# Will this change to a Trainium2 kernel pass its check?

The kernel runs 3 model parts in a row (unet, mamba780, pythia1b) on the 8 cores of one Trainium2 chip. It is written with Tile and Bass and kept as a source tree under src/, which a build step joins into one file. The check builds it, runs it in the instruction-level simulator with the race detector on, and compares the outputs with a reference. The source before the change passes.

## The change

~~~diff
--- a/src/mamba/output.py
+++ b/src/mamba/output.py
@@ -1,8 +1,10 @@
 from src.common.exchange import to_all
 from src.common.kernel import ALU, AXIS, BF
 from src.common.roots import by_act
+from src.common.stream import loaded
 from src.common.turn import columns, turn
 from src.mamba.config import EPS, INNER, LAST
+from src.mamba.plan import L_O
 def residual_rows(k, bank_a, bank_b):
     s, a = k.sb, k.act
     wide, fold, x = bank_a[:].bitcast(BF), bank_b[:].bitcast(BF), s["xrow"]
@@ -24,7 +26,7 @@
     a.copy(s["xres"][:].rearrange("p c t -> p (c t)"), turned).then_inc(k.sem("mo.x"), 1)
 def partial24(k, bank):
     s, pe, a, p = k.sb, k.pe, k.act, k.pool
-    pe.wait_ge(k.sem("w.mo"), 16 * 3)
+    pe.wait_ge(*loaded(k, L_O))
     pe.wait_ge(k.sem("mg.t"), 1)
     for m in range(3):
         for n in range(3):
--- a/src/mamba/plan.py
+++ b/src/mamba/plan.py
@@ -31,8 +31,8 @@
 PLAN += pack("UG", 12288, [("pb2", (P, CH), BF)])
 PLAN += pack("MA", 16992, [("rxs", (96, 3, 512), BF), ("vald3", (P, MINE), BF)])
 FIRST = UNET_LOADS
-L_U, L_UX, L_BC, L_BCX, L_Z, L_ZX, L_KP = range(FIRST, FIRST + 7)
-LOADS = FIRST + 7
+L_U, L_UX, L_BC, L_BCX, L_KP, L_Z, L_ZX, L_O = range(FIRST, FIRST + 8)
+LOADS = FIRST + 8
 def _rows(dst, src):
     by = src.rearrange("(r q) n -> r q n", q=160)
     return [(dst[:, 0:8], src.rearrange("(r q) n -> q r n", q=160)[0:128])] + [(dst[:, 8 + h], by[:, 128 + h : 160 : 2]) for h in range(2)]
@@ -45,13 +45,13 @@
     out = []
     for dst, src in ((wub[:, :, U:BC], mine), (wub[:, :, BC:WIDTH], w["u"][:, 3072:3328]), (k.sb["wz"], w["z"])):
         out += [_rows(dst, src[0:1280]), _extra(dst, src)]
-    return out
+    return out[:4], out[4:]
 def dt_loads(k):
     dst, src = k.sb["wdt"], k.ins["mamba780_w_dt"]
     return _rows(dst, src[0:1280]) + _extra(dst, src)
 def output_loads(k):
     by = k.ins["mamba780_w_o"].rearrange("(m p) n -> p m n", p=128)
-    return [(k.sb["wor"][:, m], by[:, m]) for m in range(3)]
+    return [[(k.sb["wor"][:, m], by[:, m]) for m in range(3)]]
 def vectors(k):
     s, ins = k.sb, {x: k.ins[f"mamba780_{x}"] for x in ("g_a", "taps", "dt_bias", "a_log", "skip", "g_o")}
     g, r = ins["g_a"], s["mvrow"]
--- a/src/pythia/plan.py
+++ b/src/pythia/plan.py
@@ -17,7 +17,7 @@
     ("upb", (P, UP, TOK), F32), ("hid", (P, UP, TOK), BF), ("eye8", (P, 128), BF)])
 PLAN += pack("MA", 0, [("rv", (P, 8, 2 * TOK), F32), ("po", (P, CHUNKS, TOK), F32), ("ysl", (P, 2, TOK), F32),
                           ("y2s", (TOK, HEAD), BF), ("smx", (TOK, 4), F32)])
-L_VP, L_UP0, L_UP1, L_DN0, L_PO, L_DN1 = range(MAMBA_LOADS, MAMBA_LOADS + 6)
+L_VP, L_UP0, L_UP1, L_PO, L_DN0, L_DN1 = range(MAMBA_LOADS, MAMBA_LOADS + 6)
 def _thirds(dst, src, cuts):
     return [(dst[:, a:b], src[:, a:b]) for a, b in zip(cuts, cuts[1:])]
 def _rows(x):
--- a/src/pythia/prep.py
+++ b/src/pythia/prep.py
@@ -27,12 +27,12 @@
     v.wait_ge(dv, 3)
     v.scalar_tensor_tensor(rot[:, 0:32], eye[0:64, 32:64], sin[0:64], rot[:, 0:32], ALU.mult, ALU.add).then_inc(dv, 1)
     v.scalar_tensor_tensor(rot[:, 32:64], eye[0:64, 0:32], sin[0:64], rot[:, 32:64], ALU.mult, ALU.add).then_inc(dv, 1)
-def keys(k, banks, spare):
+def keys(k, groups, banks, spare):
     s, pe, a, kp, ka = k.sb, k.pe, k.act, k.sem("pk.pe"), k.sem("pk.ac")
     pe.wait_ge(ring(k, L_KP), TURN * (L_KP // RING + 1))
-    for g in range(6):
+    for g in groups:
         m, b0, bank = g // 3, 8 * (g % 3), banks[g % 2][:].bitcast(BF)
-        if g >= 2:
+        if g - groups[0] >= 2:
             pe.wait_ge(ka, g - 1)
         for i in range(8):
             mm = pe.transpose(bank[:, 128 * i : 128 * i + 128], s["kp"][:, b0 + i, 128 * m : 128 * m + 128], s["eye_bf"][:])
--- a/src/schedule.py
+++ b/src/schedule.py
@@ -25,7 +25,6 @@
     conv.block1(k)
     load.late_dmas(k)
     after_gather(k, 0, k.act)
-    stream.issue_by(k.act, k.sem("w.mo"), mamba.output_loads(k))
     prep.dmas(k)
     warm(k, 27, k.ps[7])
     conv.convolve1(k)
@@ -42,29 +41,27 @@
     stream.issue_by(k.pool, k.sem("w.qkv"), pythia.attention(k, "q"))
     conv.block3(k)
     after_gather(k, 2, k.sp)
-    stream.issue(k, mamba.L_U, mamba.loads(k))
-    stream.issue(k, pythia.L_KP, pythia.early(k))
+    first, later = mamba.loads(k)
+    stream.issue(k, mamba.L_U, first + pythia.early(k) + later)
     after_gather(k, 2, k.pool)
     stream.issue_by(k.pool, k.sem("w.dt"), mamba.dt_loads(k))
-    stream.issue_by(k.pool, k.sem("w.qkv"), pythia.attention(k, "v"))
     prep.columns(k, k.ps[7])
     prep.diagonals(k)
     warm(k, 24, k.ps[5])
     attention.run(k, p_prep.dmas)
     conv.send(k, 3, "gB")
+    k.pe.wait_ge(k.sem("un.h"), 8)
+    p_prep.keys(k, range(0, 3), (k.ps[4], k.ps[5]), k.ps[7])
     prep.gains(k)
-    k.pe.wait_ge(k.sem("un.h"), 8)
-    warm(k, 14, k.ps[5])
+    warm(k, 3, k.ps[7])
     output.project(k)
     prep.late_gains(k)
-    p_prep.columns(k, k.ps[5])
-    p_prep.keys(k, (k.ps[0], k.ps[1]), k.ps[7])
+    p_prep.columns(k, k.ps[6])
+    p_prep.keys(k, range(3, 6), (k.ps[0], k.ps[1]), k.ps[7])
 def mamba_stream(k, y0):
     after_gather(k, 4, k.sp)
-    stream.issue(k, pythia.L_VP, pythia.values(k) + pythia.up(k, 0) + pythia.up(k, 1))
+    stream.issue(k, mamba.L_O, mamba.output_loads(k) + pythia.values(k) + pythia.up(k, 0) + pythia.up(k, 1))
     output.own_rows(k, y0)
-    k.sp.wait_ge(k.sem("mj.pe"), 8)
-    stream.issue(k, pythia.L_DN0, pythia.down(k, 0))
 def mamba_layer(k, y0):
     b = k.ps
     k.pe.wait_ge(k.sem("pk.ac"), 6)
@@ -98,7 +95,7 @@
     k.pool.wait_ge(k.sem("mj.pe"), 6)
     rows.residual(k)
     output.send_rows(k, y0)
-    stream.issue_by(k.pool, k.sem("w.qkv"), pythia.attention(k, "k"))
+    stream.issue_by(k.pool, k.sem("w.qkv"), pythia.attention(k, "kv"))
     rows.repeat(k)
     k.pe.wait_ge(k.sem("mf.ac"), 16)
     ssd.link(k, b[7])
@@ -151,7 +148,7 @@
     b = k.ps
     k.sp.wait_ge(k.sem("mj.pe"), 11)
     k.sp.wait_ge(k.sem("mg.r24"), 64)
-    stream.issue(k, pythia.L_PO, pythia.out(k) + pythia.down(k, 1))
+    stream.issue(k, pythia.L_PO, pythia.out(k) + pythia.down(k, 0) + pythia.down(k, 1))
     k.pe.wait_ge(k.sem("mg.t"), 4)
     m_output.sum24(k, b[6])
     rows.partial_pe(k, 2, b[2], (k.sem("mo.x"), 4))
~~~

## Review

The change reorders stream loads, splits keys in two and moves the output weights onto the ring. First question: in what order does src/schedule.py issue the streams, waits and key transposes?

~~~text
$ cat -n src/schedule.py | sed -n '1,80p'
1	from concourse import mybir
2	from src.common import arena, stream
3	from src.common.exchange import GAIN, PIECES, arrival, on_rank0_wait, sends_done
4	from src.common.kernel import BF
5	from src.common.warm import warm
6	from src.common.tables import EXP, GELU, SILU, SQRT, load_table
7	from src.mamba import conv as m_conv, decay, gate, norm, output as m_output, plan as mamba, prep, proj, rows, ssd
8	from src.pythia import attention as p_attention, ffn, norm as p_norm, output as p_output, plan as pythia, prep as p_prep, qkv as p_qkv
9	from src.unet import attention, conv, load, output, plan as unet
10	from src.unet.config import TAPS
11	def after_sends(k, n, *engs):
12	    for eng in engs:
13	        eng.wait_ge(k.sem(f"agl{n}"), PIECES)
14	def after_gather(k, n, *engs):
15	    for eng in engs:
16	        eng.wait_ge(arrival(k, n, "B"), 16 * (n // 2 + 1))
17	def unet_layer(k):
18	    load.dmas(k)
19	    stream.issue(k, unet.L_C1, unet.taps(k, 1, TAPS[:2]))
20	    q, key = unet.query_key(k, "q"), unet.query_key(k, "k")
21	    load.turn(k)
22	    prep.columns_begin(k)
23	    rows.squares_begin(k)
24	    prep.masks(k)
25	    conv.block1(k)
26	    load.late_dmas(k)
27	    after_gather(k, 0, k.act)
28	    stream.issue_by(k.act, k.sem("w.mo"), mamba.output_loads(k))
29	    prep.dmas(k)
30	    warm(k, 27, k.ps[7])
31	    conv.convolve1(k)
32	    after_gather(k, 0, k.sp)
33	    stream.issue(k, unet.L_C2, unet.taps(k, 2, TAPS) + q[:1])
34	    conv.block2(k)
35	    after_sends(k, 1, k.sp, k.act)
36	    stream.issue(k, unet.L_K, key[:1] + q[1:] + key[1:])
37	    stream.issue_by(k.act, k.sem("w.v"), unet.value(k))
38	    stream.issue_by(k.act, k.sem("w.o"), unet.out(k))
39	    warm(k, 25, k.ps[0])
40	    conv.convolve2(k)
41	    after_sends(k, 1, k.pool)
42	    stream.issue_by(k.pool, k.sem("w.qkv"), pythia.attention(k, "q"))
43	    conv.block3(k)
44	    after_gather(k, 2, k.sp)
45	    stream.issue(k, mamba.L_U, mamba.loads(k))
46	    stream.issue(k, pythia.L_KP, pythia.early(k))
47	    after_gather(k, 2, k.pool)
48	    stream.issue_by(k.pool, k.sem("w.dt"), mamba.dt_loads(k))
49	    stream.issue_by(k.pool, k.sem("w.qkv"), pythia.attention(k, "v"))
50	    prep.columns(k, k.ps[7])
51	    prep.diagonals(k)
52	    warm(k, 24, k.ps[5])
53	    attention.run(k, p_prep.dmas)
54	    conv.send(k, 3, "gB")
55	    prep.gains(k)
56	    k.pe.wait_ge(k.sem("un.h"), 8)
57	    warm(k, 14, k.ps[5])
58	    output.project(k)
59	    prep.late_gains(k)
60	    p_prep.columns(k, k.ps[5])
61	    p_prep.keys(k, (k.ps[0], k.ps[1]), k.ps[7])
62	def mamba_stream(k, y0):
63	    after_gather(k, 4, k.sp)
64	    stream.issue(k, pythia.L_VP, pythia.values(k) + pythia.up(k, 0) + pythia.up(k, 1))
65	    output.own_rows(k, y0)
66	    k.sp.wait_ge(k.sem("mj.pe"), 8)
67	    stream.issue(k, pythia.L_DN0, pythia.down(k, 0))
68	def mamba_layer(k, y0):
69	    b = k.ps
70	    k.pe.wait_ge(k.sem("pk.ac"), 6)
71	    norm.squares(k)
72	    output.turn_rows(k, b[5])
73	    def aside(k):
74	        proj.dt(k, b[0])
75	        norm.sums(k, b[7])
76	    proj.first(k, (b[3], b[1], b[2]), aside)
77	    decay.steps(k, b[0])
78	    norm.spread(k, b[6])
79	    decay.cumulate(k, b[0])
80	    decay.fades(k, 0, b[7], "mn.dv", 1)
~~~

Lines 44 to 67 show the old order: U, BC and Z loads on the ring, then KP, then VP and the up loads, with DN0 behind mj.pe 8. Next question: in what order do the remaining layers run?

~~~text
$ cat -n src/schedule.py | sed -n '80,159p'
80	    decay.fades(k, 0, b[7], "mn.dv", 1)
81	    decay.fades(k, 1, b[0], "md.dv", 8)
82	    decay.fades(k, 2, b[6], "mn.dv", 2)
83	    m_conv.pad(k)
84	    for x in (0, 1, 2):
85	        m_conv.scale(k, x)
86	    decay.fades(k, 3, b[7], "mf.ac", 4)
87	    decay.fades(k, 4, b[0], "mf.ac", 8)
88	    decay.factors(k)
89	    load_table(k, SILU)
90	    proj.channels(k, b[4], 128)
91	    for x in (0, 1):
92	        m_conv.taps(k, x)
93	        m_conv.activate(k, x)
94	    m_conv.scale(k, 3)
95	    k.pe.wait_ge(k.sem("un.y"), 4)
96	    proj.channels(k, b[5], 256)
97	    m_conv.scale(k, 4)
98	    k.pool.wait_ge(k.sem("mj.pe"), 6)
99	    rows.residual(k)
100	    output.send_rows(k, y0)
101	    stream.issue_by(k.pool, k.sem("w.qkv"), pythia.attention(k, "k"))
102	    rows.repeat(k)
103	    k.pe.wait_ge(k.sem("mf.ac"), 16)
104	    ssd.link(k, b[7])
105	    for x in (2, 3, 4):
106	        m_conv.taps(k, x)
107	        m_conv.activate(k, x)
108	    ssd.turn(k)
109	    ssd.values(k)
110	    proj.gate(k, b[6], 2, "mf.ac", 12)
111	    gate.silu(k, 2, b[6])
112	    ssd.late_values(k, 1)
113	    ssd.state(k, 2, b[0])
114	    ssd.state_copy(k, 2, b[0])
115	    ssd.inside(k, 2, b[1])
116	    ssd.late_values(k, 0)
117	    ssd.carried_pe(k, 2, b[2])
118	    ssd.carried_dve(k, 2, b[2])
119	    ssd.state(k, 1, b[3])
120	    ssd.inside(k, 1, b[5])
121	    ssd.inside(k, 0, b[4])
122	    gate.gate(k, 2, b[1])
123	    ssd.state_copy(k, 1, b[3])
124	    rows.spread(k, 0, b[2], (k.sem("ms.dv"), 11))
125	    gate.turn(k, 2, b[6])
126	    m_output.partial24(k, b[7])
127	    ssd.carried_pe(k, 1, b[0])
128	    k.pe.wait_ge(k.sem("mg.dv"), 1)
129	    k.pe.wait_ge(k.sem("mr.rx"), 1)
130	    m_output.residual_rows(k, b[1], b[2])
131	    proj.gate(k, b[3], 1, "ms.dv", 12)
132	    gate.silu(k, 1, b[3])
133	    ssd.carried_dve(k, 1, b[0])
134	    gate.gate(k, 1, b[5])
135	    m_output.residual_turn(k, b[2])
136	    proj.gate(k, b[6], 0, "mg.t", 2)
137	    gate.silu(k, 0, b[6])
138	    gate.turn(k, 1, b[3])
139	    gate.gate(k, 0, b[4])
140	    rows.spread(k, 1, b[7], (k.sem("mo.p24"), 1))
141	    rows.spread(k, 2, b[1], (k.sem("mo.x"), 3))
142	    rows.partial_pe(k, 0, b[0], (k.sem("ms.dv"), 13))
143	    rows.copy(k, 0, b[0])
144	    gate.turn(k, 0, b[6])
145	    load_table(k, SQRT)
146	    rows.squares_send(k)
147	    rows.partial_pe(k, 1, b[7], (k.sem("mr.rx"), 2))
148	    rows.copy(k, 1, b[7])
149	    p_prep.gains(k)
150	def pythia_layer(k, y1):
151	    b = k.ps
152	    k.sp.wait_ge(k.sem("mj.pe"), 11)
153	    k.sp.wait_ge(k.sem("mg.r24"), 64)
154	    stream.issue(k, pythia.L_PO, pythia.out(k) + pythia.down(k, 1))
155	    k.pe.wait_ge(k.sem("mg.t"), 4)
156	    m_output.sum24(k, b[6])
157	    rows.partial_pe(k, 2, b[2], (k.sem("mo.x"), 4))
158	    rows.copy(k, 2, b[2])
159	    rows.partial_pe(k, 3, b[5], (k.sem("mg.dv"), 2))
~~~

Question: how does src/common/stream.py count ring loads and what does loaded return?

~~~text
$ cat -n src/common/stream.py | sed -n '1,60p'
1	RING = 8
2	TURN = 48
3	def ring(k, i):
4	    return k.sem(f"w{i % RING}")
5	def loaded(k, i):
6	    return ring(k, i), TURN * (i // RING + 1)
7	def issue(k, first, loads):
8	    for i, parts in enumerate(loads, first):
9	        assert len(parts) == 3
10	        if i >= RING:
11	            k.sp.wait_ge(ring(k, i), TURN * (i // RING))
12	        for dst, src in parts:
13	            k.sp.dma_start(out=dst, in_=src).then_inc(ring(k, i), 16)
14	def issue_by(eng, sem, parts):
15	    for dst, src in parts:
16	        eng.dma_start(out=dst, in_=src).then_inc(sem, 16)
~~~

The schedule lines to 80 name mamba.loads without its body. Question: which tiles lie where in src/mamba/plan.py and how many DMAs does each load group hold?

~~~text
$ cat -n src/mamba/plan.py | sed -n '1,75p'
1	from concourse import bass
2	from src.common.arena import pack
3	from src.common.kernel import BF, F32, P
4	from src.mamba.config import BC, CH, CHUNKS, EXTRA, HEADS, LAST, MINE, ROWS, U, WIDTH
5	from src.unet.plan import LOADS as UNET_LOADS
6	KC = CHUNKS + EXTRA
7	PLAN = pack("CONST", 4096, [("tri", (P, 128), F32), ("ones_f", (P, 128), F32), ("mask4", (P, 512), BF), ("mask_f", (P, 512), F32)])
8	PLAN += pack("MW", 0, [("wub", (P, KC, WIDTH), BF), ("wz", (P, KC, MINE), BF), ("wdt", (P, KC, HEADS), BF)])
9	PLAN += pack("CONST", 1632, [("tri_bf", (P, 128), BF), ("dah", (P, 18), BF), ("dal", (P, 18), BF), ("gT24", (P, 3, 32), BF)])
10	PLAN += pack("MO", 0, [("wor", (P, 3, CH), BF)])
11	PLAN += pack("UG", 0, [("rx", (ROWS, 3, CH), BF), ("r24", (96, 2, CH), BF), ("link", (P, 384), BF), ("put2", (P, 2, 128), BF), ("pb", (P, 2, CH), BF),
12	                       ("ssg24", (LAST, 8), F32), ("ssr", (96, 8, 3), F32)])
13	PLAN += pack("UG", 9216, [("yb", (P, 3, 512), BF)])
14	PLAN += pack("UG", 15360, [("p24", (96, 512), BF)])
15	PLAN += pack("MA", 7680, [("rb", (P, 3, CH), BF)])
16	PLAN += pack("UA", 6400, [
17	    ("E", (P, 18, 128), BF), ("vald", (P, 3, MINE), BF), ("vald2", (P, 2, MINE), BF), ("S1", (P, MINE), BF), ("S2", (P, MINE), BF),
18	    ("ysum", (P, 2, MINE), F32)])
19	PLAN += pack("UA", 19456, [("wcol", (P, 10), BF), ("pick", (P, 80), BF)])
20	PLAN += pack("UA", 2560, [("xrow", (LAST, CH), BF), ("xres", (P, 12, LAST), BF)])
21	PLAN += pack("MA", 0, [("sq", (P, CHUNKS, 384), BF)])
22	PLAN += pack("MA", 0, [("sz", (P, 3, MINE), BF), ("mg", (P, 3, MINE), BF), ("gT", (P, 3, 384), BF), ("sqj", (P, MINE), BF)])
23	PLAN += pack("MA", 7680, [("Rb", (P, 384), F32), ("uS", (P, 5, 392), BF), ("valT", (P, 3, 384), BF), ("putT", (P, 384), BF), ("getT", (P, 384), BF)])
24	PLAN += pack("MA", 16992, [
25	    ("dg", (P, 20, 128), BF), ("dskip", (P, 3, 128), BF), ("mvrow", (17, 128), BF), ("trow", (4, 640), BF), ("brow3", (1, 18), BF),
26	    ("gcol", (P, 17), F32), ("tapc", (P, 20), F32), ("b18", (P, 18), F32), ("skc", (P, 3), F32), ("rst", (P, 3), F32),
27	    ("dx", (P, 18), F32), ("dl", (P, 18), F32), ("dt", (P, 18), F32), ("da", (P, 18), F32), ("na", (P, 6), F32), ("nrl", (P, 18), F32),
28	    ("tot", (P, 18), F32), ("er", (P, 18), F32), ("de", (P, 18), F32), ("et", (P, 18), F32), ("ssq", (P, 3), F32),
29	    ("rs", (96, 3), F32), ("rs24", (24, 1), F32), ("pickx", (P, 80), F32),
30	    ("f2", (P, 12), F32), ("f3", (P, 6), F32)])
31	PLAN += pack("UG", 12288, [("pb2", (P, CH), BF)])
32	PLAN += pack("MA", 16992, [("rxs", (96, 3, 512), BF), ("vald3", (P, MINE), BF)])
33	FIRST = UNET_LOADS
34	L_U, L_UX, L_BC, L_BCX, L_Z, L_ZX, L_KP = range(FIRST, FIRST + 7)
35	LOADS = FIRST + 7
36	def _rows(dst, src):
37	    by = src.rearrange("(r q) n -> r q n", q=160)
38	    return [(dst[:, 0:8], src.rearrange("(r q) n -> q r n", q=160)[0:128])] + [(dst[:, 8 + h], by[:, 128 + h : 160 : 2]) for h in range(2)]
39	def _extra(dst, src):
40	    last = src[1408:1440].rearrange("(c h) n -> c h n", h=2)
41	    return [(dst[:, 10], src[1280:1408]), (dst[0:96, 11], src[1440:1536]), (dst[0:16, 12:14], last)]
42	def loads(k):
43	    wub, w = k.sb["wub"], {x: k.ins[f"mamba780_w_{x}"] for x in "zu"}
44	    mine = w["u"][:, bass.ds(k.rank(k.sp) * MINE, MINE)]
45	    out = []
46	    for dst, src in ((wub[:, :, U:BC], mine), (wub[:, :, BC:WIDTH], w["u"][:, 3072:3328]), (k.sb["wz"], w["z"])):
47	        out += [_rows(dst, src[0:1280]), _extra(dst, src)]
48	    return out
49	def dt_loads(k):
50	    dst, src = k.sb["wdt"], k.ins["mamba780_w_dt"]
51	    return _rows(dst, src[0:1280]) + _extra(dst, src)
52	def output_loads(k):
53	    by = k.ins["mamba780_w_o"].rearrange("(m p) n -> p m n", p=128)
54	    return [(k.sb["wor"][:, m], by[:, m]) for m in range(3)]
55	def vectors(k):
56	    s, ins = k.sb, {x: k.ins[f"mamba780_{x}"] for x in ("g_a", "taps", "dt_bias", "a_log", "skip", "g_o")}
57	    g, r = ins["g_a"], s["mvrow"]
58	    by = g[0:1280].rearrange("(r q) -> r q", q=160)
59	    out = [(r[0:8, :], by[:, 0:128], False)]
60	    out += [(r[8 + h : 9 + h, :].rearrange("o (r c) -> o r c", r=8), by[:, 128 + h : 160 : 2].unsqueeze(0), True) for h in range(2)]
61	    out += [(r[10:11, :], g[1280:1408].unsqueeze(0), False), (r[11:12, 0:96], g[1440:1536].unsqueeze(0), False)]
62	    out += [(r[12 + h : 13 + h, 0:16], g[1408 + h : 1440 : 2].unsqueeze(0), True) for h in range(2)]
63	    out += [(r[14:17, :], ins["g_o"].rearrange("(m p) -> m p", p=128), False)]
64	    mine = ins["taps"][:, bass.ds(k.rank(k.act) * MINE, MINE)]
65	    out += [(s["trow"][:, 0:384], mine, False), (s["trow"][:, 384:640], ins["taps"][:, 3072:3328], False)]
66	    return out + [(s["brow3"][:, 6 * i : 6 * i + 6], ins[x].unsqueeze(0), False) for i, x in enumerate(("dt_bias", "a_log", "skip"))]
~~~

The schedule lines to 80 name Pythia loads without their bodies. Question: what does src/pythia/plan.py place and in what groups does it load?

~~~text
$ cat -n src/pythia/plan.py | sed -n '1,75p'
1	from src.common.arena import pack
2	from src.common.kernel import BF, F32, P
3	from src.mamba.plan import L_KP, LOADS as MAMBA_LOADS
4	from src.pythia.config import CHUNKS, HEAD, NROWS, OWN, TOK, UP
5	PLAN = pack("PK", 0, [("kT", (P, 2, TOK, 128), BF), ("pwq", (P, CHUNKS, HEAD), BF), ("pwk", (P, CHUNKS, HEAD), BF), ("pwv", (P, CHUNKS, HEAD), BF),
6	                      ("vp", (P, TOK, HEAD), BF)])
7	PLAN += pack("MA", 0, [("kp", (P, TOK, HEAD), BF)])
8	PLAN += pack("UW", 0, [("wup", (P, CHUNKS, 128 * UP), BF)])
9	PLAN += [("wdown", (P, UP, 2048), BF, "MW", 0), ("pwo", (P, 2, 2048), BF, "MW", 32768)]
10	PLAN += pack("SPARE", 3584, [("prow", (NROWS, 128), BF), ("pcol", (P, NROWS), F32), ("rot", (64, 64), BF)])
11	PLAN += pack("UA", 1280, [("y2row", (TOK, 2048), BF)])
12	PLAN += pack("UA", 6400, [
13	    ("xT", (P, CHUNKS, TOK), BF), ("ha", (P, CHUNKS, TOK), BF), ("hm", (P, CHUNKS, TOK), BF), ("pgain", (P, 4, CHUNKS, TOK), BF), ("pt1", (P, CHUNKS, TOK), BF),
14	    ("xf", (P, OWN, TOK), F32), ("xsq", (P, OWN, TOK), BF), ("xh", (P, OWN, TOK), BF), ("rsb", (P, TOK), F32), ("lnm", (P, TOK), F32), ("lnr", (P, TOK), F32),
15	    ("dgs", (TOK, TOK), F32), ("qk", (P, 2, 2, TOK), BF), ("vT", (P, 2, TOK), F32), ("prod", (P, 2, TOK), F32), ("sS", (P, TOK), F32),
16	    ("pe1", (TOK, 130), BF), ("pT", (P, TOK), BF), ("dg2", (TOK, 2, TOK), F32), ("rp", (P, 2, TOK), F32), ("mixT", (P, 2, TOK), BF),
17	    ("upb", (P, UP, TOK), F32), ("hid", (P, UP, TOK), BF), ("eye8", (P, 128), BF)])
18	PLAN += pack("MA", 0, [("rv", (P, 8, 2 * TOK), F32), ("po", (P, CHUNKS, TOK), F32), ("ysl", (P, 2, TOK), F32),
19	                          ("y2s", (TOK, HEAD), BF), ("smx", (TOK, 4), F32)])
20	L_VP, L_UP0, L_UP1, L_DN0, L_PO, L_DN1 = range(MAMBA_LOADS, MAMBA_LOADS + 6)
21	def _thirds(dst, src, cuts):
22	    return [(dst[:, a:b], src[:, a:b]) for a, b in zip(cuts, cuts[1:])]
23	def _rows(x):
24	    return x.rearrange("(k p) n -> p k n", p=128)
25	def early(k):
26	    past = k.ins["pythia1b_k_past"].rearrange("b o s e -> s (b o) e")
27	    return [_thirds(k.sb["kp"], past, (0, 8, 16, 24))]
28	def attention(k, names):
29	    return [(k.sb[f"pw{x}"][:], _rows(k.ins[f"pythia1b_w_{x}"])) for x in names]
30	def values(k):
31	    return [_thirds(k.sb["vp"], k.ins["pythia1b_v_past"].rearrange("b o s e -> s (b o) e"), (0, 8, 16, 24))]
32	def up(k, half):
33	    cuts = (0, 3, 6, 8) if half == 0 else (8, 11, 14, 16)
34	    return [_thirds(k.sb["wup"], _rows(k.ins["pythia1b_w_up"]), cuts)]
35	def down(k, half):
36	    cuts = (0, 2, 3, 4) if half == 0 else (4, 6, 7, 8)
37	    return [_thirds(k.sb["wdown"], _rows(k.ins["pythia1b_w_down"]), cuts)]
38	def out(k):
39	    o, w = _rows(k.ins["pythia1b_w_o"]), k.sb["pwo"]
40	    return [[(w[:, 0], o[:, 0]), (w[:, 1, 0:1024], o[:, 1, 0:1024]), (w[:, 1, 1024:2048], o[:, 1, 1024:2048])]]
~~~

Those lines showed eight ring semaphores, w0 to w7, each shared by loads whose numbers differ by eight and raised by 48 per load, three DMAs per load, and wdown in MW from 0 over wub, wz and wdt. Question: which lines name a load number, loaded or ring?

~~~text
$ grep -rnE '\bL_[A-Z0-9]+\b|loaded|ring\(|LOADS' src
src/mamba/plan.py:5:from src.unet.plan import LOADS as UNET_LOADS
src/mamba/plan.py:33:FIRST = UNET_LOADS
src/mamba/plan.py:34:L_U, L_UX, L_BC, L_BCX, L_Z, L_ZX, L_KP = range(FIRST, FIRST + 7)
src/mamba/plan.py:35:LOADS = FIRST + 7
src/mamba/prep.py:3:from src.common.stream import loaded
src/mamba/prep.py:6:from src.mamba.plan import L_BC, L_BCX, L_U, L_UX, L_Z, L_ZX, vectors
src/mamba/prep.py:69:    for eng, loads in ((k.dve, (L_U, L_UX, L_BC, L_BCX)), (k.act, (L_Z, L_ZX))):
src/mamba/prep.py:71:            eng.wait_ge(*loaded(k, i))
src/pythia/output.py:6:from src.pythia.plan import L_DN0, L_DN1, L_PO
src/pythia/output.py:16:    pe.wait_ge(ring(k, L_PO), TURN * (L_PO // RING + 1))
src/pythia/output.py:21:    for load in (L_DN0, L_DN1):
src/pythia/output.py:22:        pe.wait_ge(ring(k, load), TURN * (load // RING + 1))
src/pythia/plan.py:3:from src.mamba.plan import L_KP, LOADS as MAMBA_LOADS
src/pythia/plan.py:20:L_VP, L_UP0, L_UP1, L_DN0, L_PO, L_DN1 = range(MAMBA_LOADS, MAMBA_LOADS + 6)
src/pythia/attention.py:4:from src.pythia.plan import L_VP
src/pythia/attention.py:50:    pe.wait_ge(ring(k, L_VP), TURN * (L_VP // RING + 1))
src/pythia/ffn.py:4:from src.pythia.plan import L_UP0, L_UP1
src/pythia/ffn.py:8:    for load in (L_UP0, L_UP1):
src/pythia/ffn.py:9:        pe.wait_ge(ring(k, load), TURN * (load // RING + 1))
src/pythia/prep.py:5:from src.pythia.plan import L_KP
src/pythia/prep.py:32:    pe.wait_ge(ring(k, L_KP), TURN * (L_KP // RING + 1))
src/schedule.py:19:    stream.issue(k, unet.L_C1, unet.taps(k, 1, TAPS[:2]))
src/schedule.py:33:    stream.issue(k, unet.L_C2, unet.taps(k, 2, TAPS) + q[:1])
src/schedule.py:36:    stream.issue(k, unet.L_K, key[:1] + q[1:] + key[1:])
src/schedule.py:45:    stream.issue(k, mamba.L_U, mamba.loads(k))
src/schedule.py:46:    stream.issue(k, pythia.L_KP, pythia.early(k))
src/schedule.py:64:    stream.issue(k, pythia.L_VP, pythia.values(k) + pythia.up(k, 0) + pythia.up(k, 1))
src/schedule.py:67:    stream.issue(k, pythia.L_DN0, pythia.down(k, 0))
src/schedule.py:154:    stream.issue(k, pythia.L_PO, pythia.out(k) + pythia.down(k, 1))
src/schedule.py:232:        k.sp.wait_ge(*stream.loaded(k, pythia.L_DN1))
src/common/stream.py:3:def ring(k, i):
src/common/stream.py:5:def loaded(k, i):
src/common/stream.py:6:    return ring(k, i), TURN * (i // RING + 1)
src/common/stream.py:11:            k.sp.wait_ge(ring(k, i), TURN * (i // RING))
src/common/stream.py:13:            k.sp.dma_start(out=dst, in_=src).then_inc(ring(k, i), 16)
src/unet/plan.py:57:L_C1, L_C2, L_Q, L_K, L_QS, L_KS = 0, 2, 5, 6, 7, 8
src/unet/plan.py:58:LOADS = 9
src/unet/conv.py:4:from src.common.stream import loaded
src/unet/conv.py:7:from src.unet.plan import L_C1, L_C2
src/unet/conv.py:57:    ready = [loaded(k, L_C1), loaded(k, L_C1 + 1), (k.sem("w.c1"), 48)]
(49 lines in all)
~~~

LOADS of the UNet plan is 9, so the numbers after the change are L_KP 13, L_Z 14, L_ZX 15, L_O 16, L_VP 17, L_PO 20, L_DN0 21 and L_DN1 22. Question: who waits on w.mo and w.qkv, and which lines touch wor, pwk and pwv?

~~~text
$ grep -rnE 'w\.mo|w\.qkv|"wor"|"pwk"|"pwv"|pw\{|"un\.h"|"mj\.pe"|"pk\.|pythia1b_w_[qkv]|kp, ka|dv = k.sem' src
src/mamba/proj.py:9:        (bank, lambda ch, at=at: w[:, ch, at : at + 128], lambda ch, a, b: y[:, ch, a:b], k.sem("mj.pe")) for bank, at in zip(banks, (U, BC, BC + 128))], (2, aside))
src/mamba/proj.py:16:        whole(k, bank[:, 6 * i : 6 * i + 6], lambda ch: y[:, ch, 128 * i : 128 * i + 128], lambda ch: w[:, ch], k.sem("mj.pe"))
src/mamba/proj.py:18:    whole(k, bank[:, 0:384], lambda ch: k.sb["wub"][:, ch, U + at : U + at + 128], lambda ch: k.sb["yT"][:, ch], k.sem("mj.pe"))
src/mamba/proj.py:22:    whole(k, bank[:, 0:MINE], lambda ch: y[:, ch, 128 * i : 128 * i + 128], lambda ch: w[:, ch], k.sem("mj.pe"))
src/mamba/output.py:27:    pe.wait_ge(k.sem("w.mo"), 16 * 3)
src/mamba/output.py:31:            mm = pe.matmul(bank[32 * n : 32 * n + 32, :], s["gT24"][:, m], s["wor"][:, m, 512 * n : 512 * n + 512], start=(m == 0), stop=(m == 2),
src/mamba/decay.py:8:    v.wait_ge(k.sem("mj.pe"), 3)
src/mamba/rows.py:44:        mm = pe.matmul(bank[:], s["gT"][:, m, 128 * i : 128 * i + 128], s["wor"][:, m, 512 * n : 512 * n + 512], start=(m == 0), stop=(m == 2))
src/mamba/gate.py:6:    k.act.wait_ge(k.sem("mj.pe"), 11 - c)
src/mamba/plan.py:10:PLAN += pack("MO", 0, [("wor", (P, 3, CH), BF)])
src/mamba/plan.py:54:    return [(k.sb["wor"][:, m], by[:, m]) for m in range(3)]
src/mamba/conv.py:11:    v.wait_ge(k.sem("mj.pe"), READY[x])
src/pythia/plan.py:5:PLAN = pack("PK", 0, [("kT", (P, 2, TOK, 128), BF), ("pwq", (P, CHUNKS, HEAD), BF), ("pwk", (P, CHUNKS, HEAD), BF), ("pwv", (P, CHUNKS, HEAD), BF),
src/pythia/plan.py:29:    return [(k.sb[f"pw{x}"][:], _rows(k.ins[f"pythia1b_w_{x}"])) for x in names]
src/pythia/attention.py:10:    pe.wait_ge(k.sem("pk.ac"), 6)
src/pythia/qkv.py:3:WEIGHTS = ("pwq", "pwk", "pwv")
src/pythia/qkv.py:8:    pe.wait_ge(k.sem("w.qkv"), 16 * 3)
src/pythia/prep.py:31:    s, pe, a, kp, ka = k.sb, k.pe, k.act, k.sem("pk.pe"), k.sem("pk.ac")
src/schedule.py:28:    stream.issue_by(k.act, k.sem("w.mo"), mamba.output_loads(k))
src/schedule.py:42:    stream.issue_by(k.pool, k.sem("w.qkv"), pythia.attention(k, "q"))
src/schedule.py:49:    stream.issue_by(k.pool, k.sem("w.qkv"), pythia.attention(k, "v"))
src/schedule.py:56:    k.pe.wait_ge(k.sem("un.h"), 8)
src/schedule.py:66:    k.sp.wait_ge(k.sem("mj.pe"), 8)
src/schedule.py:70:    k.pe.wait_ge(k.sem("pk.ac"), 6)
src/schedule.py:98:    k.pool.wait_ge(k.sem("mj.pe"), 6)
src/schedule.py:101:    stream.issue_by(k.pool, k.sem("w.qkv"), pythia.attention(k, "k"))
src/schedule.py:152:    k.sp.wait_ge(k.sem("mj.pe"), 11)
src/unet/conv.py:34:    s, a, h = k.sb, k.act, k.sem("un.h")
src/unet/conv.py:42:    gather160(k, n, k.sb[buf], k.sb["h0"][:], k.sb["h1"], CUT, k.sem("un.h"), 2 * n + 2)
src/unet/conv.py:73:    v.wait_ge(k.sem("un.h"), 2)
src/unet/attention.py:106:    v.tensor_tensor(s[h][:], mixed, s[rec][:], ALU.mult).then_inc(k.sem("un.h"), 1)
~~~

That showed the w.qkv wait for 48 at src/pythia/qkv.py line 8, the w.mo wait at src/mamba/output.py line 27, and a second reader of wor at src/mamba/rows.py line 44. Question: which UNet tiles lie in the MO, MA, PK and MW regions of src/unet/plan.py?

~~~text
$ cat -n src/unet/plan.py | sed -n '1,80p'
1	from concourse import bass
2	from src.common.kernel import BF, F32, P
3	from src.unet.config import CHUNKS, MINE, POS
4	PLAN = [
5	    ("eye", (P, 128), F32, "CONST", 0),
6	    ("groups", (P, 512), BF, "CONST", 512),
7	    ("groups_f", (P, 512), F32, "UA", 14944),
8	    ("eye_bf", (P, 128), BF, "CONST", 2560),
9	    ("ones_bf", (P, 128), BF, "CONST", 2816),
10	    ("wc1", (P, CHUNKS, 3, MINE), BF, "UW", 0),
11	    ("wc2", (P, CHUNKS, 3, MINE), BF, "UW", 9600),
12	    ("wq", (P, CHUNKS, 192), BF, "UW", 19200),
13	    ("wk", (P, CHUNKS, 192), BF, "UW", 23040),
14	    ("wv", (P, CHUNKS, MINE), BF, "UW", 26880),
15	    ("wo", (P, CHUNKS, MINE), BF, "UW", 30080),
16	    ("gA", (P, CHUNKS, POS), BF, "UG", 0),
17	    ("gB", (P, CHUNKS, POS), BF, "UG", 10240),
18	    ("xt", (P, 4, MINE), BF, "UA", 0),
19	    ("x0", (P, 512), BF, "UA", 1280),
20	    ("x1", (P, 128), BF, "UA", 2304),
21	    ("xn0", (P, 512), F32, "UA", 2560),
22	    ("xn1", (P, 128), F32, "UA", 4608),
23	    ("h0", (P, 512), BF, "UA", 5120),
24	    ("h1", (P, 128), BF, "UA", 6144),
25	    ("vrow", (16, MINE), BF, "UA", 6400),
26	    ("vrow4", (16, 128), BF, "UA", 6720),
27	    ("vec", (P, 11, 2), F32, "UA", 6976),
28	    ("gn_st", (P, 12), F32, "UA", 7072),
29	    ("gn_mv", (P, 4), F32, "UA", 7136),
30	    ("gn_gm", (P, 4), F32, "UA", 7168),
31	    ("gn_hi", (P, 4), BF, "CONST", 1536),
32	    ("gn_lo", (P, 4), BF, "CONST", 1568),
33	    ("gn_ms", (P, 2), F32, "CONST", 1600),
34	    ("gn_sc", (P, 2), F32, "UA", 7200),
35	    ("gn_bi", (P, 2), F32, "UA", 7232),
36	    ("brow", (4, 128), BF, "UA", 7264),
37	    ("brv", (1, MINE), BF, "UA", 7520),
38	    ("bcol", (P, 4), F32, "UA", 7840),
39	    ("bvb", (P, MINE), F32, "UA", 7872),
40	    ("q0", (P, 512), BF, "UA", 8512),
41	    ("k0", (P, 512), BF, "UA", 9536),
42	    ("qs", (P, 256), BF, "UA", 10560),
43	    ("ks", (P, 512), BF, "UA", 11072),
44	    ("v0", (P, 4, MINE), BF, "UA", 12096),
45	    ("negm", (P, 3, 4), BF, "UA", 13376),
46	    ("mrow", (P, 512), BF, "UA", 13408),
47	    ("mrowc", (P, 256), BF, "UA", 14432),
48	    ("rec0", (P, 512), F32, "UA", 14944),
49	    ("rec1", (P, 128), F32, "UA", 16992),
50	    ("inv64", (P, 128), BF, "CONST", 3072),
51	    ("warm", (P, 512), BF, "MA", 26496),
52	    ("neghalf", (P, 128), F32, "CONST", 3456),
53	    ("pt", (P, 2, 4, 512), BF, "UG", 0),
54	    ("ptc", (P, 4, 512), BF, "MA", 12288),
55	    ("yT", (P, CHUNKS, 384), BF, "YT", 0),
56	]
57	L_C1, L_C2, L_Q, L_K, L_QS, L_KS = 0, 2, 5, 6, 7, 8
58	LOADS = 9
59	def _rows(dst, src):
60	    by = src.rearrange("(r q) n -> r q n", q=160)
61	    return [(dst[:, 0:8], src.rearrange("(r q) n -> q r n", q=160)[0:128])] + [(dst[:, 8 + h], by[:, 128 + h : 160 : 2]) for h in range(2)]
62	def taps(k, c, js):
63	    return [_rows(k.sb[f"wc{c}"][:, :, j], k.ins[f"unet_w_c{c}"][j]) for j in js]
64	def query_key(k, x):
65	    dst, src, odd = k.sb[f"w{x}"], k.ins[f"unet_w_{x}"], k.rank(k.sp) % 2
66	    return [_rows(dst[:, :, 0:128], src[:, bass.ds(odd * 192, 128)]), _rows(dst[:, :, 128:192], src[:, 128:192])]
67	def value(k):
68	    dst, src, odd = k.sb["wv"], k.ins["unet_w_v"], k.rank(k.act) % 2
69	    return _rows(dst[:, :, 0:128], src[:, bass.ds(odd * 192, 128)]) + _rows(dst[:, :, 128:160], src[:, bass.ds(odd * 32 + 128, 32)])
70	def out(k):
71	    src, wo = k.ins["unet_w_o"], k.sb["wo"]
72	    by = src.rearrange("(k q) n -> q k n", q=320)
73	    last = src.rearrange("(k q) n -> k q n", q=320)[:, 128:192].rearrange("k (x h) n -> k x (h n)", h=2)
74	    return [(wo[:, 0:8:2], by[0:128]), (wo[:, 1:8:2], by[192:320]), (wo[:, 8:10].rearrange("p h n -> p (h n)"), last)]
~~~

MO holds wor from byte 0, and kp fills MA 0 to 12288 where ptc begins. Question: what does keys in src/pythia/prep.py do with its banks, its spare and pk.ac?

~~~text
$ cat -n src/pythia/prep.py | sed -n '1,62p'
1	from src.common.kernel import ACT, ALU, BF
2	from src.common.stream import RING, TURN, ring
3	from src.common.warm import warm
4	from src.pythia.config import CHUNKS, COS, NROWS, ROT, ROWS, SCALE, SIN, TOK
5	from src.pythia.plan import L_KP
6	NVEC = len(ROWS) + 4
7	def dmas(k):
8	    s, ld, ins = k.sb, k.sem("pp.ld"), k.ins
9	    at = 0
10	    for name, n in ROWS:
11	        k.act.dma_start(out=s["prow"][at : at + n, :], in_=ins[f"pythia1b_{name}"].rearrange("(k p) -> k p", p=128)).then_inc(ld, 16)
12	        at += n
13	    for row, name in ((COS, "cos"), (SIN, "sin")):
14	        for half in (0, ROT):
15	            k.act.dma_start(out=s["prow"][row : row + 1, half : half + ROT], in_=ins[f"pythia1b_{name}"]).then_inc(ld, 16)
16	def columns(k, bank):
17	    s, pe, v, dv = k.sb, k.pe, k.dve, k.sem("pp.dv")
18	    b, eye, rot = bank[:].bitcast(BF), s["eye"], s["rot"]
19	    pe.wait_ge(k.sem("pp.ld"), 16 * NVEC)
20	    pe.transpose(b[:, 0:NROWS], s["prow"][:], s["eye_bf"][0:NROWS, 0:NROWS]).then_inc(k.sem("pp.pe"), 1)
21	    v.wait_ge(k.sem("pp.pe"), 1)
22	    v.tensor_copy(s["pcol"][:], b[:, 0:NROWS]).then_inc(dv, 1)
23	    cos, sin = s["pcol"][:, COS : COS + 1], s["pcol"][:, SIN : SIN + 1]
24	    v.wait_ge(dv, 1)
25	    v.tensor_scalar(sin[32:64], sin[32:64], -1.0, None, ALU.mult).then_inc(dv, 1)
26	    v.tensor_scalar(rot[:], eye[0:64, 0:64], cos[0:64], None, ALU.mult).then_inc(dv, 1)
27	    v.wait_ge(dv, 3)
28	    v.scalar_tensor_tensor(rot[:, 0:32], eye[0:64, 32:64], sin[0:64], rot[:, 0:32], ALU.mult, ALU.add).then_inc(dv, 1)
29	    v.scalar_tensor_tensor(rot[:, 32:64], eye[0:64, 0:32], sin[0:64], rot[:, 32:64], ALU.mult, ALU.add).then_inc(dv, 1)
30	def keys(k, banks, spare):
31	    s, pe, a, kp, ka = k.sb, k.pe, k.act, k.sem("pk.pe"), k.sem("pk.ac")
32	    pe.wait_ge(ring(k, L_KP), TURN * (L_KP // RING + 1))
33	    for g in range(6):
34	        m, b0, bank = g // 3, 8 * (g % 3), banks[g % 2][:].bitcast(BF)
35	        if g >= 2:
36	            pe.wait_ge(ka, g - 1)
37	        for i in range(8):
38	            mm = pe.transpose(bank[:, 128 * i : 128 * i + 128], s["kp"][:, b0 + i, 128 * m : 128 * m + 128], s["eye_bf"][:])
39	        mm.then_inc(kp, 1)
40	        warm(k, 3, spare)
41	        a.wait_ge(kp, g + 1)
42	        a.activation(s["kT"][:, m, b0 : b0 + 8].rearrange("p b s -> p (b s)"), bank, ACT.Copy, scale=SCALE).then_inc(ka, 1)
43	def gains(k):
44	    for i in range(4):
45	        src = k.sb["pcol"][:, CHUNKS * i : CHUNKS * i + CHUNKS].unsqueeze(2).to_broadcast([128, CHUNKS, TOK])
46	        k.dve.tensor_copy(k.sb["pgain"][:, i], src).then_inc(k.sem("pg.dv"), 1)
~~~

Keys copy a bank on ACT and count pk.ac once per group, so the second part starts at g 3 on banks[1] and waits for 4 at g 5. Question: which banks do the first 80 lines of src/unet/attention.py use, and which engine reads each?

~~~text
$ cat -n src/unet/attention.py | sed -n '1,80p'
1	from src.common.exchange import PIECES
2	from src.common.kernel import ACT, ALU, AXIS
3	from src.common.tables import EXP_LN, load_table
4	from src.unet import qkv
5	RING = ((6, 7), (0, 1))
6	TURNED = ((2, 3), (4, 5))
7	def score(k, t):
8	    pe, s = k.pe, k.sb
9	    lo, hi = (k.ps[b] for b in RING[t % 2])
10	    q, key, at = (s["q0"], s["k0"], 128 * t) if t < 4 else (s["qs"], s["ks"], 128 * (t - 4))
11	    if t == 0:
12	        pe.wait_ge(k.sem("un.qa"), 1)
13	        pe.wait_ge(k.sem("un.qd"), 1)
14	    elif t == 4:
15	        pe.wait_ge(k.sem("un.qa"), 2)
16	        pe.wait_ge(k.sem("un.qd"), 2)
17	    if t >= 2:
18	        pe.wait_ge(k.sem("un.mx"), 2 * t - 2)
19	    if t == 5:
20	        pe.wait_ge(k.sem("un.ex"), 1)
21	    pe.matmul(lo[:], q[0:64, at : at + 128], key[0:64, :])
22	    pe.matmul(hi[:], q[64:128, at : at + 128], key[64:128, :]).then_inc(k.sem("un.sc"), 1)
23	def maximum(k, t):
24	    v = k.dve
25	    v.wait_ge(k.sem("un.sc"), t + 1)
26	    for i, bank in enumerate(RING[t % 2]):
27	        head, col = (i, t) if t < 4 else (2, t - 4 + 2 * i)
28	        v.tensor_reduce(k.sb["negm"][:, head, col : col + 1], k.ps[bank][:], AXIS.X, ALU.max, negate=True).then_inc(k.sem("un.mx"), 1)
29	def spread(k, bank, base, head, cols):
30	    for i, col in enumerate(cols):
31	        lhs = k.sb["negm"][:, head, col : col + 1].to_broadcast([128, 64])
32	        mm = k.pe.matmul(bank[base : base + 64, 128 * i : 128 * i + 128], lhs, k.sb["eye_bf"][:], tile_position=(0, base))
33	    return mm
34	def minus_max(k, bank, rows, value):
35	    k.pe.wait_ge(k.sem("un.mx"), value)
36	    for base, head, cols in rows:
37	        mm = spread(k, bank, base, head, cols)
38	    mm.then_inc(k.sem("un.st"), 1)
39	def scores_t(k, bank, cols, base, key, q, mrow):
40	    rows = slice(base, base + 64)
41	    k.pe.matmul(bank[:, cols], key[rows], q[rows], start=True, stop=False)
42	    return k.pe.matmul(bank[:, cols], k.sb["inv64"][rows], mrow[rows], start=False, stop=True)
43	def own(k, rt):
44	    pe, a, s, ex = k.pe, k.act, k.sb, k.sem("un.ex")
45	    if rt == 0:
46	        pe.wait_ge(ex, 1)
47	        pe.wait_ge(k.sem("un.qa"), 2)
48	        pe.wait_ge(k.sem("un.qd"), 2)
49	    elif rt == 1:
50	        pe.wait_ge(k.sem("un.qd"), 3)
51	    else:
52	        pe.wait_ge(ex, 2 * rt - 1)
53	    r = slice(128 * rt, 128 * rt + 128)
54	    for i, b in enumerate(TURNED[rt % 2]):
55	        mm = scores_t(k, k.ps[b], slice(0, 512), 64 * i, s["k0"][:, r], s["q0"][:], s["mrow"][:])
56	    mm.then_inc(k.sem("un.st"), 1)
57	    if rt == 3:
58	        a.wait_ge(k.sem("un.st"), 5)
59	        a.copy(s["mrowc"][:], k.ps[6][:, 0:256]).then_inc(ex, 1)
60	    a.wait_ge(k.sem("un.st"), 2 + rt if rt < 3 else 6)
61	    for i, b in enumerate(TURNED[rt % 2]):
62	        a.activation(s["pt"][:, i, rt], k.ps[b][:], ACT.Exp).then_inc(ex, 1)
63	def shared(k, pair):
64	    pe, a, s, ex = k.pe, k.act, k.sb, k.sem("un.ex")
65	    pe.wait_ge(ex, 8 if pair == 0 else 10)
66	    for rt in range(2):
67	        for half in range(2):
68	            r = slice(256 * pair + 128 * rt, 256 * pair + 128 * rt + 128)
69	            bank, cols = k.ps[TURNED[pair][half]], slice(256 * rt, 256 * rt + 256)
70	            mm = scores_t(k, bank, cols, 64 * half, s["ks"][:, r], s["qs"][:], s["mrowc"][:])
71	    mm.then_inc(k.sem("un.st"), 1)
72	    a.wait_ge(k.sem("un.st"), 7 + pair)
73	    for half in range(2):
74	        src = k.ps[TURNED[pair][half]][:].rearrange("p (r t) -> p r t", r=2)
75	        a.activation(s["ptc"][:, 2 * pair : 2 * pair + 2, 256 * half : 256 * half + 256], src, ACT.Exp).then_inc(ex, 1)
76	def mix_own(k, rt):
77	    k.pe.wait_ge(k.sem("un.ex"), 2 * rt + 3 if rt < 3 else 10)
78	    if rt == 0:
79	        k.pe.wait_ge(k.sem("un.mx"), 12)
80	    for bank in (0, 1):
~~~

Question: how do the later lines place the softmax sums and mixed outputs in banks, and where is un.h counted?

~~~text
$ cat -n src/unet/attention.py | sed -n '80,150p'
80	    for bank in (0, 1):
81	        for head in range(2):
82	            val = k.sb["ones_bf"][:, 0:64] if bank else k.sb["v0"][:, rt, 64 * head : 64 * head + 64]
83	            mm = k.pe.matmul(k.ps[bank][64 * head : 64 * head + 64, :], val, k.sb["pt"][:, head, rt], start=(rt == 0), stop=(rt == 3),
84	                             tile_position=(0, 64 * head))
85	    if rt == 3:
86	        mm.then_inc(k.sem("un.st"), 1)
87	def mix_shared(k):
88	    k.pe.wait_ge(k.sem("un.ex"), 14)
89	    for rt in range(4):
90	        for bank, val in ((6, k.sb["v0"][:, rt, 128:160]), (7, k.sb["ones_bf"][:, 0:32])):
91	            for j in range(4):
92	                mm = k.pe.matmul(k.ps[bank][32 * j : 32 * j + 32, 0:128], val, k.sb["ptc"][:, rt, 128 * j : 128 * j + 128],
93	                                 start=(rt == 0), stop=(rt == 3), tile_position=(0, 32 * j))
94	    mm.then_inc(k.sem("un.st"), 1)
95	def normalize(k, i):
96	    a, v, s = k.act, k.dve, k.sb
97	    rec, mixed, sums, h = (("rec0", k.ps[0][:], k.ps[1][:], "h0"), ("rec1", k.ps[6][:, 0:128], k.ps[7][:, 0:128], "h1"))[i]
98	    ln = k.sem("un.ln")
99	    a.wait_ge(k.sem("un.st"), 9 + i)
100	    a.activation(s[rec][:], sums, ACT.Ln).then_inc(ln, 1)
101	    a.wait_ge(ln, 1 + 2 * i)
102	    a.activation(s[rec][:], s[rec][:], ACT.Exp, scale=-1.0).then_inc(ln, 1)
103	    v.wait_ge(ln, 2 + 2 * i)
104	    if i == 0:
105	        v.wait_ge(k.sem("agl2"), PIECES)
106	    v.tensor_tensor(s[h][:], mixed, s[rec][:], ALU.mult).then_inc(k.sem("un.h"), 1)
107	def run(k, act_gap):
108	    load_table(k, EXP_LN)
109	    qkv.query_key(k)
110	    qkv.shared_query(k)
111	    qkv.evacuate(k, act_gap)
112	    score(k, 0)
113	    score(k, 1)
114	    qkv.shared_key(k)
115	    score(k, 2)
116	    qkv.value(k, (0, 1))
117	    score(k, 3)
118	    qkv.value(k, (2, 3))
119	    for t in range(4):
120	        maximum(k, t)
121	    qkv.evacuate_value(k)
122	    score(k, 4)
123	    minus_max(k, k.ps[0], ((0, 0, range(4)), (64, 1, range(4))), 8)
124	    k.act.wait_ge(k.sem("un.st"), 1)
125	    k.act.copy(k.sb["mrow"][:], k.ps[0][:]).then_inc(k.sem("un.ex"), 1)
126	    own(k, 0)
127	    own(k, 1)
128	    score(k, 5)
129	    maximum(k, 4)
130	    maximum(k, 5)
131	    own(k, 2)
132	    minus_max(k, k.ps[6], ((0, 2, (0, 1)), (64, 2, (2, 3))), 12)
133	    own(k, 3)
134	    mix_own(k, 0)
135	    mix_own(k, 1)
136	    shared(k, 0)
137	    mix_own(k, 2)
138	    shared(k, 1)
139	    mix_own(k, 3)
140	    normalize(k, 0)
141	    mix_shared(k)
142	    normalize(k, 1)
~~~

PE waits un.ex 14 at line 88 and in normalize DVE counts un.h after it reads bank 6 and after ACT has read bank 7, so banks 4 to 7 are free at un.h 8 if that comes from normalize. Question: does norm.spread in src/mamba/norm.py put a DVE wait on PE before bank 6, the new bank of columns?

~~~text
$ cat -n src/mamba/norm.py | sed -n '1,60p'
1	from src.common.exchange import arrival
2	from src.common.kernel import ACT, ALU
3	from src.mamba.config import CH, CHUNKS, EPS
4	GATHER = 4
5	SPLIT = (("mn.sqd", range(0, 7)), ("mn.sqa", range(7, 10)))
6	def squares(k):
7	    y, sq = k.sb["yT"], k.sb["sq"]
8	    for eng in (k.dve, k.act):
9	        for piece, value in (("A", 48), ("F", 96), ("B", 48)):
10	            eng.wait_ge(arrival(k, GATHER, piece), value)
11	    for ch in SPLIT[0][1]:
12	        k.dve.tensor_tensor(sq[:, ch], y[:, ch], y[:, ch], ALU.mult).then_inc(k.sem("mn.sqd"), 1)
13	    for ch in SPLIT[1][1]:
14	        k.act.activation(sq[:, ch], y[:, ch], ACT.Square).then_inc(k.sem("mn.sqa"), 1)
15	def sums(k, bank):
16	    s, pe, v, tp, dv = k.sb, k.pe, k.dve, k.sem("mn.pe"), k.sem("mn.dv")
17	    for name, chunks in SPLIT:
18	        pe.wait_ge(k.sem(name), len(chunks))
19	    for i in range(3):
20	        for ch in range(CHUNKS):
21	            mm = pe.matmul(bank[:, i : i + 1], s["sq"][:, ch, 128 * i : 128 * i + 128], s["wcol"][:, ch : ch + 1], start=(ch == 0), stop=(ch == 9))
22	    mm.then_inc(tp, 1)
23	    v.wait_ge(tp, 1)
24	    v.tensor_scalar(s["rst"][:], bank[:, 0:3], 1.0 / CH, EPS, ALU.mult, ALU.add).then_inc(dv, 1)
25	    a, ac, rst = k.act, k.sem("mn.ac"), s["rst"][:]
26	    a.wait_ge(dv, 1)
27	    a.activation(rst, rst, ACT.Ln).then_inc(ac, 1)
28	    a.wait_ge(ac, 1)
29	    a.activation(rst, rst, ACT.Exp, scale=-0.5).then_inc(ac, 1)
30	def spread(k, bank):
31	    s, pe, tp = k.sb, k.pe, k.sem("mn.pe")
32	    pe.wait_ge(k.sem("mn.ac"), 2)
33	    for i in range(3):
34	        mm = pe.matmul(bank[:, 128 * i : 128 * i + 128], s["rst"][:, i : i + 1].to_broadcast([128, 128]), s["eye"][:])
35	    mm.then_inc(tp, 1)
36	    k.dve.wait_ge(tp, 2)
37	    k.dve.tensor_copy(s["Rb"][:], bank[:, 0:384]).then_inc(k.sem("mn.dv"), 1)
~~~

Spread waits mn.ac 2, which follows the DVE step mn.dv 1, so the DVE read of bank 6 in columns comes first. Question: does the changed kernel pass the check?

## Verdict

1. The change renumbers ring loads, splits keys, moves columns to bank 6, and moves wor, pwv and the first half of wdown to later loads.
2. Counts: LOADS is 9, so the numbers are KP 13, Z 14, ZX 15, O 16, VP 17, UP 18 and 19, PO 20, DN 21 and 22. Issue order matches, each load has three DMAs, and loaded derives the value. L_O waits for 144 on w0, from loads 0, 8 and 16. w.qkv still reaches 48 with "kv".
3. Banks: PE waits un.h 8. ACT reads of banks 4 and 5 end by un.ex 14 (attention.py line 88), and banks 0, 1, 6 and 7 are read before un.h 8. The second keys part waits pk.ac 4 at g 5. PE waits pk.ac 6 before turn_rows. Bank 6 is next written by spread after mn.ac 2, which follows the DVE copy.
4. Memory: kp takes MA 0 to 12288, and ptc starts at 12288. wor is alone in MO. Both wdown halves and pwo follow mj.pe 11.
5. Readers: partial24 waits for L_O, and partial_pe follows on PE.
6. Deadlock: SP issues L_O before its mg.r24 wait, and KP depends on nothing after keys.
7. Open: the order of sq writes after kp reads; the change moves the kp reads of groups 0 to 2 and the KP load earlier. The outcome is a pass.

Forecast: passes.

## The check

~~~text
tile_stack_unet_mamba780_pythia1b.py: 39 modules, 1894 lines
Relative error of output 0 in the simulator: 2.766e-03
Relative error of output 1 in the simulator: 4.553e-03
Relative error of output 2 in the simulator: 5.439e-03
1 passed
~~~

## What the pass rests on

The check passed with output errors of at most 5.439e-03. The L_O wait in partial24 replaced the w.mo wait and is a candidate to remove. Question: does lib/concourse say whether the race detector judges by order through semaphores or by the simulated times?

~~~text
$ grep -rnE '[Rr]ace detect|RaceCondition|happens.before|vector clock' lib/concourse
(library or docs, not printed)
~~~

A judgement by order through semaphores is likely, not shown. Question: does the check fail once partial24 reads wor with no wait for load 16?

The change moved the wor loads from their own semaphore w.mo to ring load L_O, number 16, which SP issues after gather 4. The wait of PE for 144 on w0 in partial24 is the line that orders the three DMA writes of wor before its matmuls, and before those of partial_pe, which follow on PE. The mg.t wait beside it counts DVE steps and covers none of the three DMA writes of wor. Without the wait, the race detector should report a DMA write of wor against the PE read.

~~~diff
--- a/src/mamba/output.py
+++ b/src/mamba/output.py
@@ -26,7 +26,6 @@
     a.copy(s["xres"][:].rearrange("p c t -> p (c t)"), turned).then_inc(k.sem("mo.x"), 1)
 def partial24(k, bank):
     s, pe, a, p = k.sb, k.pe, k.act, k.pool
-    pe.wait_ge(*loaded(k, L_O))
     pe.wait_ge(k.sem("mg.t"), 1)
     for m in range(3):
         for n in range(3):
~~~

A data race is likely: a RaceCondition between a DMA write of wor, issued by SP in src/common/stream.py line 13, and the PE matmul of partial24 in src/mamba/output.py that reads wor.

~~~text
tile_stack_unet_mamba780_pythia1b.py: 39 modules, 1893 lines
E   concourse.bass_interp.WorkerRaceCondition: Worker process crashed during simulation: 8 (exit code 1)
E   Worker 8 raised bass_rust.RaceCondition: Single-core race (core 7)
E   READ(timed_kernel/wor_156) without proper synchronization with prior op WRITE(timed_kernel/wor_156) that updates w0 to 112, but this READ only waited on w0 >= 96. The prior op is SDMA packets on HWDGE queue of SP (qSPDynamicHW) engines 0,1,2,3,4,5,6,7,8,9,10,11,12,13,14,15 (#50 on engine 0).
E   Prior Instruction I-1680 :  SP DMACopy wait:S[w0]>=96 out=[dt.bfloat16@timed_kernel/wor_156_set:[[4608, 128], [1, 1536]]] in=[dt.bfloat16@mamba780_w_o_set:[[1536, 128], [1, 1536]]] queue=qSPDynamicHW mode=Copy oob_is_err=True cce_op=AluOpType.bypass single_packet=False ant_dge_precooked=True  update:S[w0]+=16 layer=timed_kernel
E   Current Instruction I-2420 :  PE Matmult wait:S[mg_t]>=1 out=[dt.float32@bank7_set:[[512, 32], [1, 512]]] in=[dt.bfloat16@timed_kernel/wor_156_set:[[4608, 128], [1, 512]], dt.bfloat16@timed_kernel/gT24_155_set:[[96, 128], [1, 32]]] start_tensor_calc=True stop_tensor_calc=False tile_size=(128, 32) tile_position=(0, 0)  layer=timed_kernel
E   Prior WRITE AP: PhysicalAccessPattern(ap=[[4608, 128], [1, 1536]], offset=0, dtype=dt.bfloat16, dynamic_ap_info=None, memref='timed_kernel/wor_156', memsetref='timed_kernel/wor_156_set', shape_register=None, bass_ap=None)
E   Current READ AP: PhysicalAccessPattern(ap=[[4608, 128], [1, 512]], offset=0, dtype=dt.bfloat16, dynamic_ap_info=None, memref='timed_kernel/wor_156', memsetref='timed_kernel/wor_156_set', shape_register=None, bass_ap=None)
E   Shadow view of prior WRITE:1321
E   Shadow view of current READ:1710
E   Prior Instruction Traceback:
E     File "test_sim_stack_unet_mamba780_pythia1b.py", line 1161, in test_tile_stack_unet_mamba780_pythia1b
E       _rtest()
E     File "test_sim_stack_unet_mamba780_pythia1b.py", line 867, in test_tile_stack_unet_mamba780_pythia1b
E       _ret = tile_stack_unet_mamba780_pythia1b_kernel(tc, ins, outs)
E     File "src/main.py:9, in tile_stack_unet_mamba780_pythia1b_kernel
E       schedule__run(common_kernel__Kernel(tc, ins, outs))
E     File "src/schedule.py:225, in schedule__run
E       schedule__mamba_stream(k, y0)
E     File "src/schedule.py:63, in schedule__mamba_stream
E       common_stream__issue(k, mamba_plan__L_O, mamba_plan__output_loads(k) + pythia_plan__values(k) + pythia_plan__up(k, 0) + pythia_plan__up(k, 1))
E     File "src/common/stream.py:13, in common_stream__issue
E       k.sp.dma_start(out=dst, in_=src).then_inc(common_stream__ring(k, i), 16)
E   Current Instruction Traceback:
E     File "test_sim_stack_unet_mamba780_pythia1b.py", line 1161, in test_tile_stack_unet_mamba780_pythia1b
E       _rtest()
E     File "test_sim_stack_unet_mamba780_pythia1b.py", line 867, in test_tile_stack_unet_mamba780_pythia1b
E       _ret = tile_stack_unet_mamba780_pythia1b_kernel(tc, ins, outs)
E     File "src/main.py:9, in tile_stack_unet_mamba780_pythia1b_kernel
E       schedule__run(common_kernel__Kernel(tc, ins, outs))
E     File "src/schedule.py:226, in schedule__run
E       schedule__mamba_layer(k, y0)
E     File "src/schedule.py:123, in schedule__mamba_layer
E       mamba_output__partial24(k, b[7])
E     File "src/mamba/output.py:32, in mamba_output__partial24
E       mm = pe.matmul(bank[32 * n : 32 * n + 32, :], s["gT24"][:, m], s["wor"][:, m, 512 * n : 512 * n + 512], start=(m == 0), stop=(m == 2),
E   caused by RuntimeError: in instruction I-2420: OpDebugInfo(OpDebugInfoData { op_name: None, tensorizer_id: None, filename: Some("tile_stack_unet_mamba780_pythia1b.py"), lineno: Some(624), bass_funcname: Some("mamba_output__partial24"), kernel_name: Some("test_tile_stack_unet_mamba780_pythia1b:timed_kernel"), 
1 failed
~~~

## Why

The change moves the three DMAs that fill wor from ACT and semaphore w.mo to SP as ring load L_O, number 16, on w0. In src/mamba/output.py, partial24 now makes PE wait for w0 to reach 144, the count after loads 0, 8 and 16 at 48 each, before its matmuls read wor. With that one wait removed, the check reported a RaceCondition on core 7: the PE read had waited only for w0 at 96, while the prior DMA write of wor raised w0 to 112. The runs isolate this wait, but not the split of keys, bank 6 for columns or the later wdown load. In the versions that passed, PE waited, before the matmuls of partial24, for a count that includes all three wor DMAs; the version without such a wait failed.

Read before the verdict: src/schedule.py:1-80, src/schedule.py:80-159, src/common/stream.py:1-60, src/mamba/plan.py:1-75, src/pythia/plan.py:1-75, src/unet/plan.py:1-80, src/pythia/prep.py:1-62, src/unet/attention.py:1-80, src/unet/attention.py:80-150, src/mamba/norm.py:1-60.
